# Will this change to a Trainium2 kernel pass its check?

The kernel runs 3 model parts in a row (retnet, t5enc, opt) on the 8 cores of one Trainium2 chip. It is written with Tile and Bass and kept as a source tree under src/, which a build step joins into one file. The check builds it, runs it in the instruction-level simulator with the race detector on, and compares the outputs with a reference. The source before the change passes.

## The change

~~~diff
--- a/src/common/vectors.py
+++ b/src/common/vectors.py
@@ -3,11 +3,11 @@
 class Vectors:
     def __init__(self, env, groups):
         self.env, self.at, self.tiles, self.bf16, self.rows, self.groups = env, {}, [], [], [], groups
-    def load(self):
+    def load(self, queue):
         raw, n, g = self.env.tile("vector_rows", [P, P], BF), 0, len(self.rows)
         for names, view in self.groups[g]:
             count = view.shape[0] // len(names)
-            self.env.nc.scalar.dma_start(out=raw[n : n + view.shape[0], :], in_=view)
+            queue.dma_start(out=raw[n : n + view.shape[0], :], in_=view)
             for name in names:
                 self.at[name] = g, n
                 n += count
--- a/src/retnet/layer.py
+++ b/src/retnet/layer.py
@@ -8,21 +8,19 @@
     def __init__(self, env):
         self.env = env
         self.rows = {config.CHUNKS[0]: inputs.load_blocks(env, config.CHUNKS[0])}
-        env.vectors.load()
+        env.vectors.load(env.nc.scalar)
         self.angle_rows = tables.load_angles(env)
         env.stream.start()
         env.vectors.turn()
         self.angles, self.fade, self.core = None, None, None
         self.keys, self.values, self.mixed = [], [], set()
     def prepare(self):
-        env = self.env
-        self.angles = tables.angles(env, self.angle_rows)
-        self.core = env.nc.gpsimd.partition_id()
-        self.fade = tables.fade(env)
-        env.consts.more(env)
+        self.core = self.env.nc.gpsimd.partition_id()
+        self.fade = tables.fade(self.env)
+        self.env.consts.more(self.env)
     def more_vectors(self):
         for _ in self.env.vectors.groups[1:]:
-            self.env.vectors.load()
+            self.env.vectors.load(self.env.nc.gpsimd)
         yield 20_000
         for _ in self.env.vectors.groups[1:]:
             self.env.vectors.turn()
@@ -33,10 +31,11 @@
         yield lambda: len(self.keys) == c.index
         rows = self.rows.get(c) or inputs.load_blocks(env, c)
         scale = yield from inputs.turn(env, h, c, rows)
+        self.angles = self.angles or tables.angles(env, self.angle_rows)
+        cos, sin = tables.scaled_angles(env, self.angles[c], stats.along_rows(env, scale, c), c)
+        q, k, val, gate = yield from qkvg.run(env, h, scale, cos, sin, c)
         if self.fade is None:
             self.prepare()
-        cos, sin = tables.scaled_angles(env, self.angles[c], stats.along_rows(env, scale, c), c)
-        q, k, val, gate = yield from qkvg.run(env, h, scale, cos, sin, c)
         self.keys.append(k)
         self.values.append(val)
         res = inputs.own_features(env, c, self.core)
~~~

## Review

The change moves tables.angles before prepare and moves prepare after qkvg.run, and gives later vector loads to the gpsimd queue. What does the present src/retnet/layer.py do with angles, fade, core and consts.more, and who reads them?

~~~text
$ cat -n src/retnet/layer.py | sed -n '1,80p'
1	from src.common import output, project, residual, stats
2	from src.common.dims import J, P
3	from src.common.env import BF
4	from src.common.exchange import Place
5	from src.common.weave import Soon
6	from src.retnet import config, inputs, mlp, qkvg, retention, tables
7	class Layer:
8	    def __init__(self, env):
9	        self.env = env
10	        self.rows = {config.CHUNKS[0]: inputs.load_blocks(env, config.CHUNKS[0])}
11	        env.vectors.load()
12	        self.angle_rows = tables.load_angles(env)
13	        env.stream.start()
14	        env.vectors.turn()
15	        self.angles, self.fade, self.core = None, None, None
16	        self.keys, self.values, self.mixed = [], [], set()
17	    def prepare(self):
18	        env = self.env
19	        self.angles = tables.angles(env, self.angle_rows)
20	        self.core = env.nc.gpsimd.partition_id()
21	        self.fade = tables.fade(env)
22	        env.consts.more(env)
23	    def more_vectors(self):
24	        for _ in self.env.vectors.groups[1:]:
25	            self.env.vectors.load()
26	        yield 20_000
27	        for _ in self.env.vectors.groups[1:]:
28	            self.env.vectors.turn()
29	            yield 0
30	    def line(self, c, hand_over):
31	        env, place = self.env, Place(c, c.index, c.index)
32	        h = env.exchange.feature_view(place)
33	        yield lambda: len(self.keys) == c.index
34	        rows = self.rows.get(c) or inputs.load_blocks(env, c)
35	        scale = yield from inputs.turn(env, h, c, rows)
36	        if self.fade is None:
37	            self.prepare()
38	        cos, sin = tables.scaled_angles(env, self.angles[c], stats.along_rows(env, scale, c), c)
39	        q, k, val, gate = yield from qkvg.run(env, h, scale, cos, sin, c)
40	        self.keys.append(k)
41	        self.values.append(val)
42	        res = inputs.own_features(env, c, self.core)
43	        mix = yield from retention.run(env, q, self.keys, self.values, gate, self.fade, c)
44	        self.mixed.add(c)
45	        yield from project.partial(env, "ret.o", [mix[:, e, :] for e in range(config.KV_TILES)], 2, place, c)
46	        scale = yield from residual.add_and_send(env, place, res, res, "ret.g_m", config.EPS, c)
47	        yield from mlp.run(env, h, scale, place, c)
48	        yield Soon(project.arrival(c))
49	        out = env.tile(f"out_{c.index}", [P, J, c.size], BF)
50	        for j in range(J):
51	            project.add(env, out[:, j, :], res[:, j, :], project.collect(env, place, j))
52	        hand_over(out)
53	        yield 40_000
54	        yield from output.deliver(env, out, c, 0, 20_000)
~~~

layer.py lines 36-43 show angles read by scaled_angles, core by own_features, fade by retention.run; the readers of consts.more were not shown. What do tables.py's load_angles, angles, fade and scaled_angles allocate, and on what engines?

~~~text
$ cat -n src/retnet/tables.py | sed -n '1,80p'
1	from src.common.dims import P
2	from src.common.env import ACT, ALU, BF, F32
3	from src.common.evac import copy
4	from src.common.transpose import transpose_blocks
5	from src.retnet import config
6	from concourse import mybir
7	BLOCKS = config.TOKENS // P
8	def load_angles(env):
9	    out = []
10	    for name in ("retnet_cos", "retnet_sin"):
11	        out.append(env.tile("trig_rows", [P, BLOCKS, P], BF))
12	        env.nc.scalar.dma_start(out=out[-1][:], in_=env.ins[name].rearrange("(b p) f -> p b f", p=P))
13	    return out
14	def angles(env, loaded):
15	    out = {c: [] for c in config.CHUNKS}
16	    for rows in loaded:
17	        for c in config.CHUNKS:
18	            turned = transpose_blocks(env, "wide", [rows[:, b.start // P, :] for b in c.blocks])
19	            tile = env.tile(f"ret_angles_{c.index}", [P, c.size], BF)
20	            copy(env, tile[:].rearrange("p (b q) -> p b q", q=P), turned)
21	            out[c].append(tile)
22	    return out
23	def scaled_angles(env, tables, along, chunk):
24	    out = []
25	    for name, table in zip(("ret_cos", "ret_sin"), tables):
26	        tile = env.tile(f"{name}_{chunk.index}", [P, chunk.size], F32)
27	        env.nc.vector.tensor_tensor(tile[:], table[:], along, ALU.mult)
28	        out.append(tile)
29	    return out
30	def fade(env):
31	    nc = env.nc
32	    decay = env.tile("ret_bn", [P, 1], BF)
33	    nc.gpsimd.dma_start(out=decay[:], in_=env.ins["retnet_log_decay"][0:1].partition_broadcast(P))
34	    decay32 = env.tile("ret_bn", [P, 1], F32)
35	    nc.vector.tensor_copy(decay32[:], decay[:])
36	    gap = env.tile("fade_gap", [P, config.TOKENS], mybir.dt.int32)
37	    nc.gpsimd.iota(gap[:], pattern=[[1, config.TOKENS]], base=0, channel_multiplier=-1)
38	    out = env.tile("ret_fade", [P, config.TOKENS], F32)
39	    nc.vector.tensor_scalar(out[:], gap[:], 0.0, None, ALU.max)
40	    nc.scalar.activation(out[:], out[:], ACT.Exp, scale=decay32[:])
41	    nc.vector.tensor_scalar(out[:], out[:], config.KEY_SCALE, None, ALU.mult)
42	    nc.gpsimd.affine_select(
43	        out[:], out[:], pattern=[[1, config.TOKENS]], compare_op=ALU.is_ge, fill=0.0, base=0, channel_multiplier=-1
44	    )
45	    return out
~~~

Where in src/ are the constants from consts.more, the vectors.load method, groups, core and fade mentioned, so that readers moved ahead of prepare can be found?

~~~text
$ grep -rnE 'consts\b|vectors\b|more_vectors|\.fade|\.core\b' src
src/main.py:3:from src.common.consts import Consts
src/main.py:9:from src.common.vectors import Vectors
src/main.py:35:        env.consts = Consts(env)
src/main.py:36:        env.consts.epsilons(env, layout.EPSILONS)
src/main.py:39:        env.vectors = Vectors(env, layout.vectors(ins))
src/retnet/layer.py:11:        env.vectors.load()
src/retnet/layer.py:14:        env.vectors.turn()
src/retnet/layer.py:15:        self.angles, self.fade, self.core = None, None, None
src/retnet/layer.py:20:        self.core = env.nc.gpsimd.partition_id()
src/retnet/layer.py:21:        self.fade = tables.fade(env)
src/retnet/layer.py:22:        env.consts.more(env)
src/retnet/layer.py:23:    def more_vectors(self):
src/retnet/layer.py:24:        for _ in self.env.vectors.groups[1:]:
src/retnet/layer.py:25:            self.env.vectors.load()
src/retnet/layer.py:27:        for _ in self.env.vectors.groups[1:]:
src/retnet/layer.py:28:            self.env.vectors.turn()
src/retnet/layer.py:36:        if self.fade is None:
src/retnet/layer.py:42:        res = inputs.own_features(env, c, self.core)
src/retnet/layer.py:43:        mix = yield from retention.run(env, q, self.keys, self.values, gate, self.fade, c)
src/retnet/inputs.py:25:            gain = env.vectors.columns("ret.g_a", k, HALF).unsqueeze(2).broadcast_to([P, HALF, P])
src/retnet/plan.py:36:def vectors(ins):
src/schedule.py:21:    groups = [named("opt", three), named("retnet", one), named("t5enc", two), [("vectors", first.more_vectors())]]
src/common/transpose.py:8:        env.transpose(out[:, i, :], block, env.consts.ident[0:p, 0:p])
src/common/stats.py:5:    c, bank = env.consts, env.bank("small")
src/common/stats.py:13:    accumulate(env, bank[0:1, 0 : chunk.size], [(env.consts.ones[:, 0:1], tile) for tile in tiles])
src/common/stats.py:18:    env.matmul(bank[:, 0 : chunk.size], env.consts.ones32[0:CORES, :], every[:, 0, :])
src/common/stats.py:30:        scalar.activation(out, source, ACT.Ln, scale=1.0 / D, bias=self.env.consts.eps[self.eps][:])
src/common/stats.py:43:                env.matmul(bank[:, n : n + 1], tokens, env.consts.ones32[0:CORES, 0:1])
src/common/project.py:32:    accumulate(env, out, [(env.consts.ident[:], parts[:, r, :]) for r in range(CORES)])
src/common/vectors.py:18:        env.transpose(turned[:, 0:n], raw[0:n, :], env.consts.ident[0:n, 0:n])
src/common/env.py:12:        self.consts = self.vectors = self.stream = self.exchange = self.results = None
src/common/env.py:32:            self.nc.tensor.matmul(bank[:], lhsT=self.consts.zeros[:, 0:128], rhs=self.consts.zeros[:], start=True, stop=True)
src/common/residual.py:8:    env.nc.vector.tensor_scalar(out[:], x, env.vectors.column(gain, j), None, ALU.mult)
src/layout.py:77:def vectors(ins):
src/layout.py:78:    return [retnet.vectors(ins) + t5enc.vectors(ins), *opt.vectors(ins)]
src/opt/mask.py:9:        self.ident = env.consts.ident
src/opt/norm.py:28:            self.send_sums(tiles + [env.vectors.exact(bias, j).broadcast_to(shape) for j in range(J)])
src/opt/layer.py:17:            self.folded[key] = norm.Folded(env, env.vectors.exact_columns(f"opt{i}.b_{which}", 16), tiles)
src/opt/layer.py:43:            project.add(self.env, after[:, j, :], stream.x[:, j, :], total, self.env.vectors.column(bias, j))
src/opt/layer.py:63:            total, bias = project.collect(env, stream.place, j), env.vectors.column(f"opt{i}.b_down", j)
(46 lines in all)
~~~

main.py lines 35-39 create the constants and vectors. In what order are the pools, constants, exchange and layers set up?

~~~text
$ cat -n src/main.py | sed -n '1,80p'
1	from contextlib import ExitStack
2	from src import layout, schedule
3	from src.common.consts import Consts
4	from src.common.dims import EVERY
5	from src.common.env import Env
6	from src.common.exchange import Exchange
7	from src.common.output import Results
8	from src.common.stream import WeightStream
9	from src.common.vectors import Vectors
10	def input_shard_spec():
11	    spec = {}
12	    for name in ("retnet_w_q", "retnet_w_k", "retnet_w_v", "retnet_w_g", "retnet_w_up"):
13	        spec[name] = (None, EVERY)
14	    for name in ("retnet_w_o", "retnet_w_down"):
15	        spec[name] = (EVERY, None)
16	    for name in ("retnet_g_m", "retnet_log_decay"):
17	        spec[name] = (EVERY,)
18	    for name in ("w_q", "w_k", "w_v", "w_gate", "w_up"):
19	        spec[f"t5enc_{name}"] = (None, EVERY)
20	    for name in ("w_o", "w_down", "pos_bias"):
21	        spec[f"t5enc_{name}"] = (EVERY, None)
22	    for name in ("g_a", "g_m"):
23	        spec[f"t5enc_{name}"] = (EVERY,)
24	    for name in ("w_q", "w_k", "w_v", "w_up"):
25	        spec[f"opt_{name}"] = (None, None, EVERY)
26	    for name in ("w_o", "w_down"):
27	        spec[f"opt_{name}"] = (None, EVERY, None)
28	    for name in ("g_a", "b_q", "b_k", "b_v", "b_o", "g_m", "b_up", "b_down"):
29	        spec[f"opt_{name}"] = (None, EVERY)
30	    return spec
31	def tile_stack_retnet_t5enc_opt_kernel(tc, ins, outs):
32	    with ExitStack() as ctx:
33	        env = Env(tc, ctx, ins, outs, layout.SBUF, layout.BANKS)
34	        ctx.enter_context(tc.manual_schedule())
35	        env.consts = Consts(env)
36	        env.consts.epsilons(env, layout.EPSILONS)
37	        env.stream = WeightStream(env, env.arena.pool, layout.LIMIT)
38	        layout.add_loads(env.stream, ins)
39	        env.vectors = Vectors(env, layout.vectors(ins))
40	        env.exchange, env.results = Exchange(env, ctx), Results(env)
41	        schedule.run(env)
~~~

The grep named retnet/plan.py line 36 for vectors. Which memory slots and places does this plan give to the retnet tiles?

~~~text
$ cat -n src/retnet/plan.py | sed -n '1,80p'
1	from src.common.arena import Shared
2	from src.common.weights import by_columns, by_rows, rows
3	def _line(c, blocks):
4	    return [
5	        Shared(
6	            [(f"ret_angles_{c}", 768, 2), (f"ret_cos_{c}", 1536, 1), (f"ret_sin_{c}", 1536, 1)],
7	            [(f"ret_faded_{c}", blocks * 768, 1)],
8	            [(f"ret_mixT_{c}", 3072, 1)],
9	        ),
10	        (f"ret_q_{c}", 1536, 1),
11	        (f"ret_k_{c}", 1536, 1),
12	        (f"ret_val_{c}", 3072, 1),
13	        (f"ret_gate_{c}", 3072, 1),
14	        Shared([(f"ret_mix_{c}", 2048, 3)], [(f"ret_hid_{c}", 3072, 1)]),
15	        (f"ret_cols_{c}", 32, 4),
16	    ]
17	AREAS = [
18	    Shared([*_line(0, 3), *_line(1, 6)], [("trig_rows", 1536, 2), ("fade_gap", 3072, 1)]),
19	    ("ret_fade", 3072, 1),
20	    Shared([("ret_gated", 1024, 2)], [("ret_own", 512, 3)]),
21	    ("ret_bn", 32, 4),
22	    Shared([("ret_turn", 1536, 4)], [("x_junk", 4096, 1)]),
23	]
24	EARLY = [("x_rows", 4096, 3)]
25	def loads(ins):
26	    w = {k.removeprefix("retnet_w_"): v for k, v in ins.items() if k.startswith("retnet_w_")}
27	    return (
28	        by_columns("ret.q", w["q"], [256])
29	        + by_columns("ret.k", w["k"], [256])
30	        + by_rows("ret.v", w["v"], 8)
31	        + by_rows("ret.g", w["g"], 8)
32	        + by_rows("ret.o", w["o"], 2)
33	        + by_rows("ret.up", w["up"], 8)
34	        + by_rows("ret.down", w["down"], 2)
35	    )
36	def vectors(ins):
37	    return [(["ret.g_a"], rows(ins["retnet_g_a"])), (["ret.g_m"], rows(ins["retnet_g_m"]))]
~~~

The diff moves qkvg.run before prepare. What does qkvg.py allocate, yield and read while it runs?

~~~text
$ cat -n src/retnet/qkvg.py | sed -n '1,80p'
1	from src.common.dims import KT, P
2	from src.common.env import ACT, ALU, BF, F32
3	from src.common.linear import accumulate, tiles_by_token
4	from src.common.weights import Rows
5	from src.retnet import config
6	def turned(env, name, area, h, cos, sin, chunk):
7	    nc, n = env.nc, chunk.size
8	    yield from env.stream.wait([name])
9	    weight = env.stream.get(name)
10	    banks = []
11	    for first in (0, 1):
12	        banks.append(env.bank("wide"))
13	        pairs = [(weight[:, k, first : config.DK : 2], h[:, k, :]) for k in range(KT)]
14	        accumulate(env, banks[-1][:, 0:n], pairs)
15	    even, odd = banks
16	    out = env.tile(f"{area}_{chunk.index}", [P, 2, n], BF)
17	    for i, (a, b, op) in enumerate(((even, odd, ALU.subtract), (odd, even, ALU.add))):
18	        left, right = env.tile("ret_turn", [P, n], F32), env.tile("ret_turn", [P, n], F32)
19	        nc.vector.tensor_tensor(left[:], a[:, 0:n], cos[:], ALU.mult)
20	        nc.vector.tensor_tensor(right[:], b[:, 0:n], sin[:], ALU.mult)
21	        nc.vector.tensor_tensor(out[:, i, :], left[:], right[:], op)
22	    env.stream.done(name)
23	    yield 0
24	    return out
25	def by_token(env, name, area, h, scale, func, chunk):
26	    weight = Rows(env.stream, name, KT, 8)
27	    out = env.tile(f"{area}_{chunk.index}", [P, len(chunk.blocks), config.DV], BF)
28	    def evacuate(i, block, bank):
29	        env.nc.scalar.activation(out[:, i, :], bank, func, scale=scale[:, i : i + 1])
30	    tokens = lambda block: [h[:, k, block.here] for k in range(KT)]
31	    yield from tiles_by_token(env, "lin", tokens, weight, config.DV, chunk.blocks, evacuate)
32	    env.stream.done(*weight.names)
33	    return out
34	def run(env, h, scale, cos, sin, chunk):
35	    q = yield from turned(env, "ret.q.0", "ret_q", h, cos, sin, chunk)
36	    k = yield from turned(env, "ret.k.0", "ret_k", h, cos, sin, chunk)
37	    val = yield from by_token(env, "ret.v", "ret_val", h, scale, ACT.Copy, chunk)
38	    gate = yield from by_token(env, "ret.g", "ret_gate", h, scale, ACT.Silu, chunk)
39	    return q, k, val, gate
~~~

plan.py lines 17-23 put trig_rows and fade_gap in a Shared alternative to the line areas, and qkvg.py fills ret_q and ret_k. Overlap of Shared alternatives depends on arena.py. Does stack place alternatives at the same start?

~~~text
$ cat -n src/common/arena.py | sed -n '1,80p'
1	from concourse import mybir
2	from src.common.dims import BANK, P
3	class Area:
4	    def __init__(self, pool, base, slot, count):
5	        self.pool, self.base, self.slot, self.count, self.turn = pool, base, slot, count, 0
6	    def tile(self, shape, dtype, name):
7	        size = mybir.dt.size(dtype)
8	        for n in shape[1:]:
9	            size *= n
10	        assert size <= self.slot, (name, size, self.slot)
11	        at = self.base + self.turn % self.count * self.slot
12	        self.turn += 1
13	        return self.pool.tile(list(shape), dtype, name=name, offset=at)
14	class Arena:
15	    def __init__(self, tc, ctx, sbuf, banks):
16	        self.pool = pool = ctx.enter_context(tc.sbuf_pool(name="arena", bufs=1))
17	        psum = ctx.enter_context(tc.psum_pool(name="banks", bufs=1))
18	        self.sbuf = {k: Area(pool, *v) for k, v in sbuf.items()}
19	        self.banks = {k: Area(psum, first * BANK, width * BANK, n) for k, (first, width, n) in banks.items()}
20	    def tile(self, area, shape, dtype, name=None):
21	        return self.sbuf[area].tile(shape, dtype, name or area)
22	    def bank(self, area, shape=(P, 512), dtype=mybir.dt.float32, name=None):
23	        return self.banks[area].tile(shape, dtype, name or area)
24	class Shared:
25	    def __init__(self, *lists):
26	        self.lists = lists
27	def stack(base, *rows):
28	    out = {}
29	    for row in rows:
30	        if isinstance(row, Shared):
31	            stacks = [stack(base, *rows) for rows in row.lists]
32	            for areas, _ in stacks:
33	                out |= areas
34	            base = max(end for _, end in stacks)
35	            continue
36	        name, slot, count = row
37	        assert slot % 32 == 0, name
38	        out[name] = (base, slot, count)
39	        base += slot * count
40	    return out, base
~~~

The own_features call in layer.py takes core, and inputs.turn runs before the tables. Which engines, tiles and queues do load_blocks, turn and own_features use?

~~~text
$ cat -n src/retnet/inputs.py | sed -n '1,70p'
1	from concourse import bass
2	from src.common.costs import EVACUATE
3	from src.common.dims import D, FS, J, KT, P
4	from src.common.env import ACT, ALU, BF, F32
5	from src.common.evac import copy
6	from src.common.roots import inverse_root
7	from src.common.transpose import transpose_blocks
8	from src.retnet import config
9	HALF = KT // 2
10	def load_blocks(env, chunk):
11	    x, out = env.ins["retnet_x"], []
12	    for b in chunk.blocks:
13	        rows = env.tile("x_rows", [P, x.shape[1]], BF)
14	        env.nc.sync.dma_start(out=rows[:], in_=x[b.start : b.stop, :])
15	        out.append(rows)
16	    return out
17	def turn(env, every, chunk, blocks):
18	    nc = env.nc
19	    squares = env.tile(f"ret_cols_{chunk.index}", [P, len(blocks)], F32)
20	    for i, (b, rows) in enumerate(zip(chunk.blocks, blocks)):
21	        junk = env.tile("x_junk", [P, rows.shape[1]], BF)
22	        nc.scalar.activation(junk[:], rows[:], ACT.Square, accum_out=squares[:, i : i + 1])
23	        for k in (0, HALF):
24	            turned = transpose_blocks(env, "wide", [rows[:, q * P : (q + 1) * P] for q in range(k, k + HALF)])
25	            gain = env.vectors.columns("ret.g_a", k, HALF).unsqueeze(2).broadcast_to([P, HALF, P])
26	            nc.vector.tensor_tensor(every[:, k : k + HALF, b.here], turned, gain, ALU.mult)
27	            yield 0
28	    scale = env.tile(f"ret_cols_{chunk.index}", [P, len(blocks)], F32)
29	    inverse_root(env, scale[:], squares[:], 1.0 / D, config.EPS)
30	    yield EVACUATE
31	    return scale
32	def own_features(env, chunk, core):
33	    out = env.tile(f"res_{chunk.index}", [P, J, chunk.size], F32)
34	    for b in chunk.blocks:
35	        rows = env.tile("ret_own", [P, FS], BF)
36	        env.nc.gpsimd.dma_start(out=rows[:], in_=env.ins["retnet_x"][b.start : b.stop, bass.ds(core * FS, FS)])
37	        turned = transpose_blocks(env, "small", [rows[:, j * P : (j + 1) * P] for j in range(J)])
38	        copy(env, out[:, :, b.here], turned)
39	    return out
~~~

retention.run takes q, keys and fade after the moved prepare. Which of these tiles does it still read, and on which engines?

~~~text
$ cat -n src/retnet/retention.py | sed -n '1,80p'
1	from src.common.costs import EVACUATE
2	from src.common.dims import P
3	from src.common.env import ALU, BF
4	from src.common.evac import copy
5	from src.common.linear import accumulate
6	from src.common.transpose import transpose_blocks
7	from src.retnet import config
8	from src.retnet.headnorm import HeadNorm
9	def faded_scores(env, q, keys, fade, chunk):
10	    last = chunk.stop // P
11	    out = env.tile(f"ret_faded_{chunk.index}", [P, last, chunk.size], BF)
12	    for r in range(last):
13	        k, kb = keys[r * P // chunk.size], r * P % chunk.size
14	        first = max(chunk.start, r * P)
15	        at, width = first - chunk.start, chunk.stop - first
16	        bank = env.bank("ret_scores")
17	        pairs = [(k[:, i, kb : kb + P], q[:, i, at : chunk.size]) for i in range(2)]
18	        accumulate(env, bank[:, 0:width], pairs)
19	        gap = first - r * P
20	        env.nc.vector.tensor_tensor(
21	            out[:, r, at : chunk.size], bank[:, 0:width], fade[:, gap : gap + width], ALU.mult
22	        )
23	        yield 0
24	    return out
25	def run(env, q, keys, values, gate, fade, chunk):
26	    scores = yield from faded_scores(env, q, keys, fade, chunk)
27	    yield EVACUATE
28	    out = env.tile(f"ret_mixT_{chunk.index}", [P, config.KV_TILES, chunk.size], BF)
29	    blocks = chunk.blocks
30	    norm = HeadNorm(env, chunk)
31	    for i, b in enumerate(blocks):
32	        bank = env.bank("ret_mix")
33	        pairs = []
34	        for r in range(b.start // P + 1):
35	            pairs.append((scores[:, r, b.here], values[r // len(blocks)][:, r % len(blocks), :]))
36	        accumulate(env, bank[:], pairs)
37	        norm.take(i, bank[:], gate[:, i, :])
38	        yield 0
39	    norm.roots()
40	    yield 3 * EVACUATE
41	    for i, b in enumerate(blocks):
42	        gated = norm.gated(i)
43	        turned = transpose_blocks(env, "small", [gated[:, e * P : (e + 1) * P] for e in range(config.KV_TILES)])
44	        copy(env, out[:, :, b.here], turned)
45	        yield 0
46	    yield EVACUATE
47	    return out
~~~

arena.py lines 31 to 40 start alternatives at the same base, so with plan.py lines 6 to 21 fade_gap spans bytes 3072 to 6144 and ret_q_0 spans 4608 to 6144. retention.py line 17 reads q later. The outcome depends on how a tile allocated over a live one is treated. What do the documents say on overlap, release and manual schedule?

~~~text
$ grep -rnE 'overlap|manual_schedule|released|release|deadlock|offset=' docs
(library or docs, not printed)
~~~

The documents' grep pointed to docs/trainium-docs/programming-models/02-tile.md lines 29 to 54, on tiles placed by offset, which may overlap. What does that page say of a tile read after another overlapping tile was written?

~~~text
$ cat -n docs/trainium-docs/programming-models/02-tile.md | sed -n '25,100p'
(library or docs, not printed)
~~~

02-tile.md line 48 says that, for tiles placed with offset=, the first write to a tile is held until all use of the tiles written before it on those bytes is over. The order kept under manual_schedule is still open. Which document lines say whether it keeps program order on each engine?

~~~text
$ grep -rnE 'manual_schedule|Deadlock detected' docs/trainium-docs/programming-models
(library or docs, not printed)
~~~

02-tile.md line 184 says that inside a manual_schedule region without engines=, as in main.py line 34, each engine issues in written order. Line 206 says that the compile stops with a deadlock if an instruction there needs a pool slot whose release depends solely on an instruction written after it on its own engine. Does the build refuse the changed kernel over a wait cycle?

## Verdict

1. The change writes prepare (partition_id, fade, consts.more) after qkvg.run; later vector loads move to the gpsimd queue.
2. plan.py lines 6-18 and arena.py lines 27-39 place, from the retnet base, angles_0 0-1536, cos_0 1536-3072, sin_0 3072-4608, ret_q_0 4608-6144; alternatively trig_rows 0-3072 and fade_gap 3072-6144. Before, fade_gap was written and read before sin_0 and q_0. Now q_0 is written first.
3. By 02-tile.md line 48, the iota (tables.py line 37) waits for q_0's last use, the matmuls of retention.py line 17.
4. The cycle: own_features' gpsimd DMA (inputs.py line 36) is written behind the iota; its PE transposes (line 37) stand ahead of those matmuls. Manual order (02-tile.md line 184) keeps both queues.
5. trig_rows: angles still precede cos_0 and q_0, so this overlap keeps its order.
6. Point 4 weighs most and fires: deadlock.

Forecast: deadlock.

## The check

~~~text
tile_stack_retnet_t5enc_opt.py: 48 modules, 1655 lines
E   concourse.bass_interp.DeadlockException: Deadlock detected!
E   Tile ret_o_1_779 (needed by I-16687, InstRemoteWaitInc from src/common/stream.py:80) is waiting for a slot of tag 'offset=151584 bytes=8192 bufs=1 align_bytes=32' of pool 'arena' (bufs=1); all of that tag's slots are held by ret_q_0_146.
E   Tile fade_gap_531 (needed by I-532, InstIota from src/retnet/tables.py:37) is waiting for a slot of tag 'offset=103072 bytes=3072 bufs=1 align_bytes=32' of pool 'arena' (bufs=1); live tiles on the bytes of that tag's free slots: ret_q_0_359.
E   If the tiles on a line above must be live at the same time, raise bufs= for their tag or give some of them another tag.
E   If tiles on the same bytes must be live at the same time, give one of them other bytes, for example with offset= or a larger ring window.
Core 0 deadlocked waiting for tile slot ret_o_1_779 (space=SB, bytes=1048576, tag=Some("offset=151584 bytes=8192 bufs=1 align_bytes=32_arena_95")) in I-16687
Core 0 deadlocked waiting for tile slot fade_gap_531 (space=SB, bytes=393216, tag=Some("offset=103072 bytes=3072 bufs=1 align_bytes=32_arena_95")) in I-532
(cores stuck: [0]; every core's waits and its program are in check.log)
1 failed
~~~

## Finding the cause

The build refused with a slot deadlock: fade_gap waits for bytes held by a live ret_q_0, which fits the forecast overlap. A patch that keeps the late prepare must also keep flip's readers behind consts.more. Where does src/ name flip, ret_bn and fade_gap?

~~~text
$ grep -rnE 'flip|ret_bn|fade_gap|trig_rows' src
src/retnet/headnorm.py:13:        sums = self.env.tile("ret_bn", [P, 6], F32)
src/retnet/tables.py:11:        out.append(env.tile("trig_rows", [P, BLOCKS, P], BF))
src/retnet/tables.py:32:    decay = env.tile("ret_bn", [P, 1], BF)
src/retnet/tables.py:34:    decay32 = env.tile("ret_bn", [P, 1], F32)
src/retnet/tables.py:36:    gap = env.tile("fade_gap", [P, config.TOKENS], mybir.dt.int32)
src/retnet/plan.py:18:    Shared([*_line(0, 3), *_line(1, 6)], [("trig_rows", 1536, 2), ("fade_gap", 3072, 1)]),
src/retnet/plan.py:21:    ("ret_bn", 32, 4),
src/common/consts.py:14:        _, self.flip = self.ones_where(env, "flip", 1, 1 - P)
src/layout.py:15:    ("flip", 256, 1),
src/layout.py:16:    ("flip32", 512, 1),
src/t5enc/bias.py:20:        return self.env.consts.flip[:], self.loads[head].tile[:, x : x + n], slice(0, n)
~~~

The message says that ret_q_0 holds bytes of fade_gap, at offset 103072. Which other waits for tile slots or instructions does check.log list around the iota and the score matmuls?

~~~text
$ grep -rnE 'fade_gap|ret_own|ret_scores|retention.py|inputs.py:3|ret_faded' check.log
14:Core 0, ins I-547, InstDMACopy from src/retnet/inputs.py:36 deadlocked waiting for instruction I-541, InstTensorScalarAffineSelect from src/common/consts.py:23 to start in instruction I-547
15:Core 0, ins I-549, InstMatmult from src/common/env.py:35 deadlocked waiting for instruction I-547, InstDMACopy from src/retnet/inputs.py:36 to complete in instruction I-549
16:Core 0, ins I-550, InstMatmult from src/common/env.py:35 deadlocked waiting for instruction I-547, InstDMACopy from src/retnet/inputs.py:36 to complete in instruction I-550
21:Core 0, ins I-553, InstDMACopy from src/retnet/inputs.py:36 deadlocked waiting for instruction I-547, InstDMACopy from src/retnet/inputs.py:36 to start in instruction I-553
22:Core 0, ins I-555, InstMatmult from src/common/env.py:35 deadlocked waiting for instruction I-553, InstDMACopy from src/retnet/inputs.py:36 to complete in instruction I-555
25:Core 0, ins I-556, InstMatmult from src/common/env.py:35 deadlocked waiting for instruction I-553, InstDMACopy from src/retnet/inputs.py:36 to complete in instruction I-556
32:Core 0, ins I-559, InstDMACopy from src/retnet/inputs.py:36 deadlocked waiting for instruction I-553, InstDMACopy from src/retnet/inputs.py:36 to start in instruction I-559
33:Core 0, ins I-561, InstMatmult from src/common/env.py:35 deadlocked waiting for instruction I-559, InstDMACopy from src/retnet/inputs.py:36 to complete in instruction I-561
36:Core 0, ins I-562, InstMatmult from src/common/env.py:35 deadlocked waiting for instruction I-559, InstDMACopy from src/retnet/inputs.py:36 to complete in instruction I-562
45:Core 0, ins I-568, InstTensorTensor from src/retnet/retention.py:20 deadlocked waiting for instruction I-567, InstMatmult from src/common/env.py:26 to complete in instruction I-568
46:Core 0, ins I-568, InstTensorTensor from src/retnet/retention.py:20 deadlocked waiting for instruction I-537, InstTensorScalarAffineSelect from src/retnet/tables.py:42 to complete in instruction I-568
47:Core 0, ins I-568, InstTensorTensor from src/retnet/retention.py:20 deadlocked waiting for instruction I-563, InstTensorCopy from src/common/evac.py:6 to start in instruction I-568
50:Core 0, ins I-572, InstTensorTensor from src/retnet/retention.py:20 deadlocked waiting for instruction I-571, InstMatmult from src/common/env.py:26 to complete in instruction I-572
51:Core 0, ins I-572, InstTensorTensor from src/retnet/retention.py:20 deadlocked waiting for instruction I-537, InstTensorScalarAffineSelect from src/retnet/tables.py:42 to complete in instruction I-572
52:Core 0, ins I-572, InstTensorTensor from src/retnet/retention.py:20 deadlocked waiting for instruction I-568, InstTensorTensor from src/retnet/retention.py:20 to start in instruction I-572
57:Core 0, ins I-576, InstTensorTensor from src/retnet/retention.py:20 deadlocked waiting for instruction I-575, InstMatmult from src/common/env.py:26 to complete in instruction I-576
[cut]
~~~

flip is read at t5enc/bias.py line 20; if the t5enc layer has a condition on first.mixed, which layer.py fills after prepare, the order of that one reader is likely kept. check.log lines 14 to 16 and 45 to 57 show the gpsimd DMA, the transposes and the fade products waiting behind the iota. Does giving fade_gap bytes of dead tiles remove the wait on ret_q_0?

The message names fade_gap_531, wanted by the iota of tables.py line 37, held off by live ret_q_0_359. In plan.py line 18 fade_gap follows trig_rows at bytes 3072 to 6144 of the retnet area, and ret_q_0 has 4608 to 6144. The change moved prepare in layer.py behind qkvg.run, so q exists before the iota, and q is freed only by the score matmuls of retention.py line 17. The DMA of inputs.py line 36 queues on gpsimd behind the iota, its transposes wait for it on the tensor engine (check.log lines 14 to 16), and the score matmuls stand behind them. At bytes 0 to 3072 lie angles_0, cos_0 and trig_rows, whose last uses are written before prepare, and faded_0 and mixT_0 come later.

~~~diff
--- a/src/retnet/plan.py
+++ b/src/retnet/plan.py
@@ -15,7 +15,7 @@
         (f"ret_cols_{c}", 32, 4),
     ]
 AREAS = [
-    Shared([*_line(0, 3), *_line(1, 6)], [("trig_rows", 1536, 2), ("fade_gap", 3072, 1)]),
+    Shared([*_line(0, 3), *_line(1, 6)], [("trig_rows", 1536, 2)], [("fade_gap", 3072, 1)]),
     ("ret_fade", 3072, 1),
     Shared([("ret_gated", 1024, 2)], [("ret_own", 512, 3)]),
     ("ret_bn", 32, 4),
~~~

The check should pass: the iota waits for the last readers of angles_0 and cos_0, all written earlier, and the score matmuls no longer hold its slot. The late vector loads on the gpsimd queue are the part not fully traced, and a failure there would likely be another slot or queue wait.

~~~text
tile_stack_retnet_t5enc_opt.py: 48 modules, 1655 lines
Relative error of output 0 in the simulator: 4.509e-03
Relative error of output 1 in the simulator: 6.098e-03
Relative error of output 2 in the simulator: 7.608e-03
1 passed
~~~

## Why

The changed layer.py calls prepare after qkvg.run, so the iota of tables.fade is written after ret_q_0. In plan.py fade_gap had bytes 3072 to 6144 of the retnet area and ret_q_0 has 4608 to 6144. The score matmuls of retention.py line 17 still had to read ret_q_0; ahead of them stood transposes whose gpsimd DMA (inputs.py line 36) was queued behind that iota. The build stopped with a deadlock naming fade_gap_531 and ret_q_0_359. Moving fade_gap alone to bytes 0 to 3072, with the late prepare and the gpsimd vector loads kept, passed, which bears out the overlap.

In these runs, fade_gap held when its iota was written before ret_q_0 or when the two shared no bytes, and failed when the iota came between the writes and the score reads of ret_q_0 on shared bytes.

Read before the verdict: src/retnet/layer.py:1-80, src/retnet/tables.py:1-80, src/main.py:1-80, src/retnet/plan.py:1-80, src/retnet/qkvg.py:1-80, src/common/arena.py:1-80, src/retnet/inputs.py:1-70, src/retnet/retention.py:1-80, docs/trainium-docs/programming-models/02-tile.md:25-100.
